# Will this change to a Trainium2 kernel pass its check?

The kernel runs 3 model parts in a row (dinov, qwen, clip) on the 8 cores of one Trainium2 chip. It is written with Tile and Bass and kept as a source tree under src/, which a build step joins into one file. The check builds it, runs it in the instruction-level simulator with the race detector on, and compares the outputs with a reference. The source before the change passes.

## The change

~~~diff
--- a/src/common/memory.py
+++ b/src/common/memory.py
@@ -17,6 +17,7 @@
     "late_next": [(64640, 78720)],
     "late_rest": [(82528, 93792)],
     "h2": [(78720, 81792), (93792, 97632)],
+    "mix_rest": [(97632, 98656)],
     "ln2": [(159360, 165440)],
     "gate": [(165440, 167360)],
     "final": [(173344, 175264), (57120, 58656)],
@@ -96,7 +97,7 @@
 PHASES = {
     "dinov, LN1": "dinov: own const w_raw w_raw_v att x_in ln1 ln1_chunk w_o",
     "dinov, attention": "dinov: own const w_hidden.0 att exps w_o",
-    "dinov, hidden tiles": "dinov: own const w_hidden late_next late_rest h2 ln2 gate w_down.0 qwen: x_in early_send early_blk start",
+    "dinov, hidden tiles": "dinov: own const w_hidden late_next late_rest h2 mix_rest ln2 gate w_down.0 qwen: x_in early_send early_blk start",
     "dinov, down": f"dinov: const late_next late_rest w_down rows final {_FIRST}",
     "dinov, down of the rest": f"dinov: const late_rest w_down rows final {_FIRST} pt first_work",
     "qwen, first attention": f"dinov: rows final {_FIRST} pt w_first",
--- a/src/dinov/attention.py
+++ b/src/dinov/attention.py
@@ -1,21 +1,21 @@
 from src.common.basics import ACTF, P
 from src.common.counting import Section
-from src.dinov.beside import normalize, project_v, turn_mix
+from src.dinov.beside import normalize, project_v, turn_mix, v2_bias
 from src.dinov.config import E, H, NT
-from src.dinov.ln1 import BIAS_V01, BIAS_V2, turn_vectors
+from src.dinov.ln1 import BIAS_V01, turn_vectors
 from src.dinov.oproj import scale_wo, turn_own_x
-from src.dinov.plan import RING, TURN_A, V2_FROM, V2_LATE, V_FIRST, WO_UNITS
-NB = NT * NT
+from src.dinov.plan import RING, TURN_A, TURN_B, V2_FROM, V2_LATE, V_FIRST, WO_UNITS
+from src.dinov.tokens import GROUP_TILES
 UB = 4
 HEAD2_BANKS = (0, 2)
 VW = E + 2
-def block_runs(b0, b1):
-    runs, b = [], b0
-    while b < b1:
-        j, i = divmod(b, NT)
-        n = min(b1 - b, NT - i)
-        runs.append((j, i * P, n * P, (b - b0) * P))
-        b += n
+def block_runs(blocks):
+    runs = []
+    for b, (j, i) in enumerate(blocks):
+        if runs and runs[-1][0] == j and runs[-1][1] + runs[-1][2] == i * P:
+            runs[-1][2] += P
+        else:
+            runs.append([j, i * P, P, b * P])
     return runs
 class Unit:
     def __init__(self, streams, heads, acc, fresh):
@@ -23,18 +23,19 @@
 def pair_units(k):
     acc_ap = lambda a: k.acc_ps[:, a // 6, (a % 6) * VW : (a % 6 + 1) * VW]
     acc = lambda half, i: ((half * NT + i) // 6, acc_ap(half * NT + i))
-    fresh = {0, 1, 2}
-    return [Unit([(k.k01, k.q01, b, min(b + UB, NB))] * 2, (0, 1), acc, fresh) for b in range(0, NB, UB)]
-def head2_units(k):
-    bank = lambda i: HEAD2_BANKS[i // 5]
-    acc = lambda half, i: (bank(i), k.acc_ps[:, bank(i), (i % 5) * VW : (i % 5 + 1) * VW])
-    n, fresh, units = (NB + 1) // 2, set(HEAD2_BANKS), []
-    for b in range(0, n, UB):
-        streams = [(k.kq2, k.qk2, b, min(b + UB, n))]
-        if n + b < NB:
-            streams.append((k.qk2, k.kq2, n + b, min(n + b + UB, NB)))
-        units.append(Unit(streams, (2, 2), acc, fresh))
-    return units
+    fresh, blocks = {0, 1, 2}, [(j, i) for j in range(NT) for i in range(NT)]
+    return [Unit([(k.k01, k.q01, blocks[b : b + UB])] * 2, (0, 1), acc, fresh) for b in range(0, len(blocks), UB)]
+def head2_units(k, group):
+    bank, tiles = HEAD2_BANKS[group], GROUP_TILES[group]
+    at = lambda i: tiles.index(i) * VW
+    acc = lambda half, i: (bank, k.acc_ps[:, bank, at(i) : at(i) + VW])
+    blocks, fresh = [(j, i) for j in range(NT) for i in tiles], {bank}
+    n = (len(blocks) + 1) // 2
+    low, high = blocks[:n], blocks[n:]
+    return [
+        Unit([(k.kq2, k.qk2, low[b : b + UB]), (k.qk2, k.kq2, high[b : b + UB])], (2, 2), acc, fresh)
+        for b in range(0, n, UB)
+    ]
 def acc_group(k, bank, c, n, mix, exact):
     src = k.acc_ps[:, bank, c * VW : (c + n) * VW].rearrange("p (i c) -> p i c", c=VW)
     return src, mix, k.mix_exact[:, exact : exact + n, :]
@@ -44,17 +45,21 @@
         h, i = divmod(a, NT)
         groups.append(acc_group(k, a // 6, a % 6, n, k.mix[:, i : i + n, h, :], a))
     return groups
-def head2_groups(k):
-    parts = ((0, 5), (5, NT - 5))
-    return [acc_group(k, b, 0, n, k.mix[:, i : i + n, 2, :], 2 * NT + i) for b, (i, n) in zip(HEAD2_BANKS, parts)]
+def head2_groups(k, group):
+    out, tiles = [], list(GROUP_TILES[group])
+    for c, i in enumerate(tiles):
+        if not c or tiles[c - 1] != i - 1:
+            n = next(n for n in range(1, NT) if tiles[c + n : c + n + 1] != [i + n])
+            out.append(acc_group(k, HEAD2_BANKS[group], c, n, k.mix[:, i : i + n, 2, :], 2 * NT + i))
+    return out
 def score_unit(k, sec, u, unit):
     s = k.score_ps[u % 2]
     sec.pe.reach(sec.exps, u - 1)
-    todo = [block_runs(b0, b1) for _, _, b0, b1 in unit.streams]
+    todo = [block_runs(blocks) for _, _, blocks in unit.streams]
     for r in range(max(map(len, todo))):
         for half, runs in enumerate(todo):
             if r < len(runs):
-                keys, queries, _, _ = unit.streams[half]
+                keys, queries, _ = unit.streams[half]
                 rows = slice(half * E, (half + 1) * E)
                 j, q0, n, off = runs[r]
                 last = k.nc.tensor.matmul(
@@ -69,25 +74,23 @@
     s, e = k.score_ps[u % 2], k.exp_ring[u % RING]
     sec.act.reach(sec.scores, u + 1)
     sec.act.reach(sec.used, u + 1 - RING)
-    n = [(b1 - b0) * P for _, _, b0, b1 in unit.streams]
-    if n[0] == n[-1] and len(n) == 2:
-        out, in_ = e[:, :, 0 : n[0]], s[:, :, 0 : n[0]]
-    else:
-        assert len(n) == 1
-        out, in_ = e[:, 0, 0 : n[0]], s[:, 0, 0 : n[0]]
+    n = [len(blocks) * P for _, _, blocks in unit.streams]
     scale = k.scale[:, 1:2] if unit.heads[0] < 2 else k.scale[:, 0:1]
-    sec.exps.mark(k.nc.scalar.activation(out, in_, ACTF.Exp, scale=scale))
+    halves = [(slice(0, 2), n[0])] if n[0] == n[1] else [(slice(h, h + 1), n[h]) for h in range(2)]
+    for half, cols in halves:
+        last = k.nc.scalar.activation(e[:, half, 0:cols], s[:, half, 0:cols], ACTF.Exp, scale=scale)
+    sec.exps.mark(last)
 def use_unit(k, sec, u, unit):
     e = k.exp_ring[u % RING]
     sec.pe.reach(sec.exps, u + 1)
-    for half, (_, _, b0, b1) in enumerate(unit.streams):
-        for b in range(b0, b1):
-            (j, i), h = divmod(b, NT), unit.heads[half]
+    for half, (_, _, blocks) in enumerate(unit.streams):
+        for b, (j, i) in enumerate(blocks):
+            h = unit.heads[half]
             sec.pe.reach(sec.stored, sec.v_job[j, h])
             bank, out = unit.acc(half, i)
             last = k.nc.tensor.matmul(
                 out,
-                e[:, half, (b - b0) * P : (b - b0 + 1) * P],
+                e[:, half, b * P : (b + 1) * P],
                 k.v[:, j, h, :],
                 start=bank in unit.fresh,
                 stop=j == NT - 1,
@@ -99,10 +102,10 @@
     tc = k.tc
     sec = Section(k, "scores", "exps", "used", "filled", "stored", "read", "mixed", "scaled")
     sec.v_job = {(t, h): 0 for t in range(V_FIRST) for h in range(H)}
-    pair, head2 = pair_units(k), head2_units(k)
-    units, n_pair = pair + head2, len(pair)
+    pair, head2 = pair_units(k), head2_units(k, 0)
+    n_pair, n_next = len(pair), len(pair) + len(head2)
+    units = pair + head2 + head2_units(k, 1)
     pair_mix = lambda i: k.mix[:, i, 0:2, :].rearrange("p h e -> p (h e)")
-    head_mix = lambda i: k.mix[:, i, 2, :]
     def jobs():
         for t in range(V_FIRST, NT):
             project_v(k, sec, t, 0, 2 if t in V2_LATE else H)
@@ -139,33 +142,36 @@
                 next(pair_normal)
             if u == n_pair + 1:
                 next(pair_normal, None)
-            if u - n_pair in TURN_A:
+            if u - n_pair == TURN_A:
                 sec.pe.reach(sec.mixed, 4)
-                peer = u - n_pair == TURN_A[1]
-                turn_mix(k, sec, pair_mix, P, peer, k.mixA, k.bias_qkv[:, BIAS_V01 : BIAS_V01 + 1])
+                for peer in (False, True):
+                    turn_mix(k, sec, pair_mix, P, peer, k.mixA, k.bias_qkv[:, BIAS_V01 : BIAS_V01 + 1])
                 mixA_job = sec.side_jobs
+            if u == n_next:
+                sec.dve.reach(sec.used, n_next)
+                for _ in normalize(k, sec, k.safe[:, 2:3], head2_groups(k, 0), False):
+                    pass
+            if u - n_next == TURN_B:
+                sec.pe.reach(sec.mixed, 5)
+                for peer in (False, True):
+                    turn_mix(k, sec, lambda i: k.mix[:, i, 2, :], E, peer, k.mixB[0], v2_bias(k), 0)
+                mixB_job = sec.side_jobs
         use_unit(k, sec, len(units) - 1, units[-1])
         assert next(todo, "over") == "over"
-        sec.pe.reach(sec.read, 4)
-        k.constants.warm_pe(5, k.acc_ps[:, 1, :])
         sec.dve.reach(sec.used, len(units))
-        for _ in normalize(k, sec, k.safe[:, 2:3], head2_groups(k), False):
+        for _ in normalize(k, sec, k.safe[:, 2:3], head2_groups(k, 1), False):
             pass
-        bias = k.bias_qkv[0:E, BIAS_V2 : BIAS_V2 + 1]
-        for peer in (False, True):
-            sec.pe.reach(sec.mixed, 5 + peer)
-            turn_mix(k, sec, head_mix, E, peer, k.mixB, bias, k.acc_ps[:, 1, :] if peer else None)
         nu = len(units)
         sec.done.when(sec.exps, nu, *k.score_ps, *k.exp_ring, k.scale)
         sec.done.when(sec.scores, n_pair, k.q01, k.k01)
         sec.done.when(sec.scores, nu, k.qk2, k.kq2)
         sec.done.when(sec.used, nu, k.v)
         sec.done.when(sec.filled, sec.last_v, k.w_qkv, k.h, k.own_x, k.vectors.rows)
-        sec.done.when(sec.filled, sec.side_jobs, k.zeros)
         sec.done.when(sec.stored, sec.last_v, k.vectors.tile, k.bo_ls, *k.x2)
         sec.done.when(sec.stored, mixA_job, k.mixA)
-        sec.done.when(sec.stored, sec.side_jobs, k.mixB, k.mix, k.side_ps, k.acc_ps, k.ident, k.bias_qkv)
-        sec.done.when(sec.read, sec.read.n)
+        sec.done.when(sec.filled, sec.side_jobs)
+        sec.done.when(sec.stored, mixB_job, k.mixB[0], k.side_ps, k.ident, k.bias_qkv)
+        sec.done.when(sec.read, sec.read.n, k.acc_ps)
         sec.done.when(sec.scaled, sec.scaled.n, *k.w.all_of(0, "w_o"), k.ls_row)
-        sec.done.when(sec.mixed, sec.mixed.n, k.inv, k.mix_exact, k.safe)
+        sec.done.when(sec.mixed, sec.mixed.n, k.inv, k.mix, k.mix_exact, k.safe)
 
--- a/src/dinov/beside.py
+++ b/src/dinov/beside.py
@@ -1,18 +1,17 @@
 from concourse import bass
 from src.common.basics import ALU, BF16, P
 from src.common.compute import turn
-from src.dinov.config import E, KT, TH, TL
-from src.dinov.ln1 import chunk_at, COL_V
+from src.common.cores import DIE
+from src.dinov.config import E, KT, TL
+from src.dinov.ln1 import BIAS_V2, chunk_at, COL_V
 from src.dinov.plan import CHUNKS, NC
-from src.dinov.tokens import by_owner
+from src.dinov.tokens import by_owner, GROUP_CHUNKS, SIZES, SPANS
 def project_v(k, sec, t, h0, n):
     nc, bank = k.nc, k.side_ps
     cols = slice(COL_V + h0 * E, COL_V + (h0 + n) * E)
     last_c = NC - 1
-    if t < last_c:
-        parts = [(slice(0, P), k.h_own[t])]
-    elif t > last_c:
-        parts = [(slice(0, P), k.h_peer[t - NC])]
+    if t != last_c:
+        parts = [(slice(0, P), k.h[:, t, :, :])]
     else:
         parts = [(slice(0, E), k.h_own[last_c]), (slice(E, P), k.h_peer[last_c])]
     def matmuls():
@@ -59,20 +58,25 @@
         nc.vector.drain()
         add(mix, exact)
         yield
-def turn_mix(k, sec, src, m, peer, dst, bias, own_bank=None):
-    nc = k.nc
+def v2_bias(k):
+    return k.bias_qkv[0:E, BIAS_V2 : BIAS_V2 + 1]
+def turn_tokens(k, src, m, peer, bank, chunks, before, n):
+    by_token = bank[0:m, 0 : DIE * n].rearrange("q (b t) -> q b t", t=n)
+    for c in chunks:
+        at = chunk_at(c, peer)
+        i, rows = at.start // P, slice(at.start % P, at.start % P + CHUNKS[c][1])
+        last = turn(k.nc, k.ident, [(by_owner(by_token, c, before), src(i)[rows])], at=rows.start)
+    return last
+def keep_tokens(k, peer, bank, m, dst, bias):
     slots = dst[:].rearrange("q (two b) -> q two b", two=2)
-    turned = (k.side_ps[:] if own_bank is None else own_bank).bitcast(BF16)
-    side = k.peer_side if peer else k.own_side
-    def matmuls():
-        by_token = turned[0:m, 0:TH].rearrange("q (b t) -> q b t", t=TL)
-        for c, (_, n) in enumerate(CHUNKS):
-            at = chunk_at(c, peer)
-            i, rows = at.start // P, slice(at.start % P, at.start % P + n)
-            last = turn(nc, k.ident, [(by_owner(by_token, c), src(i)[rows])], at=rows.start)
-        return last
-    def store():
-        out = slots[:, bass.ds(side, 1), :].rearrange("q o b -> q (o b)")
-        return nc.vector.tensor_scalar_add(out, turned[0:m, 0:TH], bias)
-    sec.side_job(matmuls, store, own_bank is not None)
+    out = slots[:, bass.ds(k.peer_side if peer else k.own_side, 1), :].rearrange("q o b -> q (o b)")
+    return k.nc.vector.tensor_scalar_add(out, bank[0:m, 0 : out.shape[1]], bias)
+def turn_mix(k, sec, src, m, peer, dst, bias, group=None):
+    bank = (k.acc_ps[:, 1, :] if peer else k.side_ps[:]).bitcast(BF16)
+    chunks = range(NC) if group is None else GROUP_CHUNKS[group]
+    before, n = (0, TL) if group is None else (SPANS[group].start, SIZES[group])
+    sec.side_job(
+        lambda: turn_tokens(k, src, m, peer, bank, chunks, before, n),
+        lambda: keep_tokens(k, peer, bank, m, dst, bias), own_bank=peer,
+    )
 
--- a/src/dinov/ln1.py
+++ b/src/dinov/ln1.py
@@ -4,9 +4,9 @@
 from src.common.constants import rows_of, Vector, VectorTable
 from src.common.cores import ARMS, Here
 from src.common.norm import normalize_rows, row_moments, rsqrt_by_exp
-from src.dinov.config import D, E, EPS, FT, KH, KT, TH
+from src.dinov.config import D, E, EPS, FT, KH, KT
 from src.dinov.plan import CHUNKS, NC
-from src.dinov.tokens import PIECES, rows_of_piece
+from src.dinov.tokens import PIECES, rows_of_piece, TILES
 def make_constants(k):
     nc, pool = k.nc, k.const_pool
     k.ident_f = pool.tile(f32(P, P), name="ident_f")
@@ -56,9 +56,8 @@
 COL_Q01, COL_QK2, COL_K01, COL_V = 0, P, 2 * P, 3 * P
 BIAS_Q01, BIAS_K01, BIAS_QK2, BIAS_V01, BIAS_V2 = range(5)
 def chunk_at(c, peer):
-    first, n = CHUNKS[c]
-    if peer:
-        first = TH if c == NC - 1 else TH + E + first
+    first, n = P * TILES[peer][c], CHUNKS[c][1]
+    first += E if peer and c == NC - 1 else 0
     return slice(first, first + n)
 def scale_weights(k, dst, src, n, js, engine):
     for j in js:
--- a/src/dinov/oproj.py
+++ b/src/dinov/oproj.py
@@ -2,10 +2,11 @@
 from src.common.basics import ACTF, ALU, BF16, P
 from src.common.compute import turn
 from src.common.norm import by_feature, by_token, centre, feature_sums, rsqrt_by_exp
-from src.dinov.config import D, KT, R
+from src.dinov.beside import keep_tokens, turn_tokens, v2_bias
+from src.dinov.config import D, E, KT, R
 from src.dinov.mlp import BOTH, gate_up_matmuls, gate_up_store, gate_up_tile, OWN, PEER, send_hidden
 from src.dinov.plan import CAST_PIECES, FPC, LN2_PIECES, LN2_STEPS, SPLIT
-from src.dinov.tokens import SIZES, SPANS
+from src.dinov.tokens import GROUP_CHUNKS, SIZES, SPANS
 def scale_wo(k, i):
     w = k.w.at(0, "w_o", i, 0, width=D)
     return k.nc.vector.tensor_tensor(out=w, in0=w, in1=k.ls_row[:], op=ALU.mult)
@@ -34,10 +35,20 @@
     return bank[:, (m - m0) * n : (m - m0 + 1) * n]
 def oproj(k, y, g, slots):
     tok = SPANS[g]
-    got = lambda s: k.gotA[:, s, tok] if s < R else k.gotB[:, 2 * (s - R), tok]
+    got = lambda s: k.gotA[:, s, tok] if s < R else k.gotB[g][:, 2 * (s - R), :]
     for m in range(KT):
         first = slots[0] == 0 and m in [m0 for _, m0 in y]
         k.w.project(k.nc, y_tile(y, m, SIZES[g]), 0, "w_o", m * P, got, slots, start=first, skip_group_check=True)
+def turn_third_heads(k, g, banks):
+    k.mixB.append(k.segment("mix_rest").tile(bf16(E, R * SIZES[g]), f"mixB{g}"))
+    for peer, bank in enumerate(banks):
+        bank = bank[:].bitcast(BF16)
+        turn_tokens(k, lambda i: k.mix[:, i, 2, :], E, peer, bank, GROUP_CHUNKS[g], SPANS[g].start, SIZES[g])
+        keep_tokens(k, peer, bank, E, k.mixB[g], v2_bias(k))
+def send_third_heads(k, g):
+    k.exchange.scatter(f"gotB{g}", k.gotB[g][0:E], k.mixB[g][:].rearrange("p (s t) -> p s t", s=R))
+def third_heads(k, g):
+    return k.nc.vector.tensor_copy(k.gotB[g][E:P, 0::2, :], k.gotB[g][0:E, 1::2, :])
 def add_residual(k, y, g):
     n = SIZES[g]
     for (bank, m0), m1 in zip(y, (y[1][1], KT)):
@@ -53,17 +64,19 @@
     y = [[(bank(0), 0), (bank(1), 6)], [(bank(2), 0), (bank(3), 6)]]
     st = [bank(4), bank(5)]
     oproj(k, y[0], 0, A)
-    oproj(k, y[1], 1, A[0:3])
+    turn_third_heads(k, 1, [bank(6), bank(7)])
+    send_third_heads(k, 1)
     oproj(k, y[0], 0, B)
     add_residual(k, y[0], 0)
     ln = ln2(k, 0, pool, st[0])
     next(ln)
-    oproj(k, y[1], 1, A[3:7])
+    oproj(k, y[1], 1, A[0:5])
     next(ln)
-    oproj(k, y[1], 1, [*A[7:], *B[0:3]])
+    third_heads(k, 1)
+    oproj(k, y[1], 1, [*A[5:], *B[0:2]])
     next(ln, None)
     start_loads(k.ln2_done)
-    oproj(k, y[1], 1, B[3:])
+    oproj(k, y[1], 1, B[2:])
     after_wo()
     add_residual(k, y[1], 1)
     ln = ln2(k, 1, pool, st[1])
--- a/src/dinov/plan.py
+++ b/src/dinov/plan.py
@@ -65,7 +65,7 @@
 RING = 6
 V2_FROM = 2
 WO_UNITS = (4, 6, 8, 10, 12, 14, 16, 23, 26, 27, 28, 29)
-TURN_A = (3, 4)
+TURN_A, TURN_B = 3, 2
 V2_LATE = (5, 6, 7, 8)
 V_FIRST = 3
 WARM, WARM_NEXT = 9, 6
--- a/src/dinov/stages.py
+++ b/src/dinov/stages.py
@@ -5,12 +5,12 @@
 from src.dinov.down import Down
 from src.dinov.guard import exact_attention
 from src.dinov.mlp import BOTH, gate_up_tile, make_residual, send_hidden, send_residual
-from src.dinov.oproj import oproj_ln2_gate_up
+from src.dinov.oproj import oproj_ln2_gate_up, send_third_heads, third_heads
 from src.dinov.plan import (
     BEHIND_ATTENTION, BEHIND_LN2, BESIDE_HIDDEN, HIDDEN_ENDS, load_list, make_weights, NC, RING, SPLIT,
 )
 from src.dinov.qk import ln1_and_qk
-from src.dinov.tokens import SIZES
+from src.dinov.tokens import SIZES, TILES
 READS = 4
 def dinov_loads(k):
     k.w = make_weights(k)
@@ -18,18 +18,20 @@
 def attention_tiles(k):
     k.const_pool = k.segment("const")
     k.x2 = [k.segment("own").tile(f32(P, KT, n), f"x2{g}") for g, n in enumerate(SIZES)]
-    k.make("own", gotA=bf16(P, R, TL), gotB=bf16(P, R, TL))
+    k.make("own", gotA=bf16(P, R, TL))
+    k.gotB = [k.segment("own").tile(bf16(P, R, n), f"gotB{g}") for g, n in enumerate(SIZES)]
     k.make("att", h=bf16(P, NT, KT, P))
     half = k.h[:, NC - 1, :, :].rearrange("p (two j) n -> p two (j n)", two=2)
     half = [half[:, i, :].rearrange("p (j n) -> p j n", n=E) for i in range(2)]
     k.h_own = [k.h[:, c, :, :] for c in range(NC - 1)] + [half[0]]
-    k.h_peer = [k.h[:, NC + c, :, :] for c in range(NC - 1)] + [half[1]]
-    k.exchange.open([k.h, k.gotA, k.gotB], kinds=NC + 2, reads=READS)
+    k.h_peer = [k.h[:, t, :, :] for t in TILES[1][: NC - 1]] + [half[1]]
+    k.exchange.open([k.h, k.gotA, k.gotB[0]], kinds=NC + 2, reads=READS)
     k.make(
         "att", w_qkv=bf16(P, KT, 3 * HD), q01=bf16(P, T), k01=bf16(P, T), qk2=bf16(P, T), kq2=bf16(P, T),
-        v=bf16(P, NT, H, VW), mix=bf16(P, NT, H, E), mixA=bf16(P, T), mixB=bf16(E, T), inv=f32(P, 2 * NT),
+        v=bf16(P, NT, H, VW), mix=bf16(P, NT, H, E), mixA=bf16(P, T), inv=f32(P, 2 * NT),
         own_x=bf16(SIZES[0], G, D), ls_row=bf16(P, D), mix_exact=bf16(P, H * NT, E),
     )
+    k.mixB = [k.segment("att").tile(bf16(E, R * SIZES[0]), "mixB0")]
     k.nc.gpsimd.memset(k.mix_exact[:], 0.0)
     k.nc.gpsimd.memset(k.v[:, :, :, E:VW], 1.0)
     k.xt = [k.segment("x_in").tile(bf16(P, D), name=f"xt{c}") for c in range(NC)]
@@ -45,10 +47,9 @@
     k.exchange.settle(k.h)
     exact_attention(k, exp_pool)
     attention_section(k)
-    by_owner = lambda mix: mix[:].rearrange("p (s t) -> p s t", s=R)
-    k.exchange.scatter("gotA", k.gotA[:], by_owner(k.mixA))
-    k.exchange.scatter("gotB", k.gotB[0:E], by_owner(k.mixB))
-    return k.nc.vector.tensor_copy(k.gotB[E:P, 0::2, :], k.gotB[0:E, 1::2, :])
+    k.exchange.scatter("gotA", k.gotA[:], k.mixA[:].rearrange("p (s t) -> p s t", s=R))
+    send_third_heads(k, 0)
+    return third_heads(k, 0)
 def open_mlp(k, next_input):
     late = [k.segment(name) for name in ("late_next", "late_rest")]
     each = lambda name, kind, where: [s.tile(kind(n), f"{name}{g}") for g, (s, n) in enumerate(zip(where, SIZES))]
@@ -56,8 +57,8 @@
     k.hid, k.hid_got = (each(name, lambda n: bf16(P, 2, FT, n), late) for name in ("hid", "hid_got"))
     k.x2h = each("x2h", lambda n: f32(P, 2, KH, n), late)
     k.next_input = next_input
-    pairs = G + len(HIDDEN_ENDS) + 3
-    landing = [*k.h2, *k.hid_got, *k.x2h, *next_input]
+    pairs = G + len(HIDDEN_ENDS) + 4
+    landing = [k.gotB[1], *k.h2, *k.hid_got, *k.x2h, *next_input]
     k.exchange.open(landing, kinds=pairs + 2, reads=pairs + 4)
 def output_projection_to_hidden(k, got_all, next_input, beside):
     k.stream.next(BEHIND_ATTENTION, after=got_all)
--- a/src/dinov/tokens.py
+++ b/src/dinov/tokens.py
@@ -7,23 +7,26 @@
 CHUNK_RUNS = (RUNS[0:2], RUNS[2:4], RUNS[4:5])
 PIECES = (
     ((4, 0, 2, 0, 64),),
+    ((4, 2, 2, 0, 64),),
     ((1, 0, 4, 0, 16), (3, 0, 4, 0, 16)),
     ((0, 0, 4, 0, 16), (2, 0, 4, 0, 16)),
-    ((4, 2, 2, 0, 64),),
     ((0, 0, 4, 16, 8), (2, 0, 4, 16, 8)),
 )
+GROUP_CHUNKS = ((2, 3, 4), (0, 1))
+TILES = ((0, 1, 2, 3, 4), (7, 8, 5, 6, 4))
+GROUP_TILES = (range(2, 7), (0, 1, 7, 8))
 _AT = [sum(n for _, n in RUNS[:i]) for i in range(len(RUNS))]
 def rows_of_piece(x, side, piece):
     run, owner, owners, first, n = piece
     row, share = RUNS[run]
     row += share * (DIE * side + owner)
     return x[row : row + share * owners, :].rearrange("(o t) d -> o t d", t=share)[:, first : first + n, :]
-def by_owner(out, c):
+def by_owner(out, c, before=0):
     runs, owner, owners, first, n = [p[0] for p in PIECES[c]], *PIECES[c][0][1:]
     mine = out[:, owner : owner + owners]
-    at = _AT[runs[0]] + first
+    at = _AT[runs[0]] + first - before
     if len(runs) == 1:
         return mine[:, :, at : at + n]
     apart = _AT[runs[1]] - _AT[runs[0]]
-    return mine[:, :, at : at + 2 * apart].rearrange("q b (r x) -> q r b x", r=2)[:, :, :, 0:n]
+    return mine[:, :, 0 : 2 * apart].rearrange("q b (r x) -> q r b x", r=2)[:, :, :, at : at + n]
 
~~~

## Review

The change splits the third head's mix into two token groups, with gotB and mixB split too and a new segment mix_rest. First question: where does src/common/memory.py place the segments, and which segment lies at 97632 to 98656?

~~~text
$ cat -n src/common/memory.py | sed -n '1,80p'
1	from src.common import layer
2	TOP = 212832
3	_PROGRAM = {"constants": [(0, 1536)]}
4	_DINOV = {
5	    "own": [(1536, 13056)],
6	    "const": [(13056, 15488)],
7	    "w_raw": [(15488, 24704)],
8	    "w_raw_v": [(27776, 32384)],
9	    "w_hidden": [(15488, 64640), (110208, 159360)],
10	    "w_o": [(175968, TOP)],
11	    "w_down": [(175968, TOP), (15488, 27776)],
12	    "att": [(64640, 139744)],
13	    "x_in": [(139744, 162400)],
14	    "ln1": [(162400, 169312)],
15	    "ln1_chunk": [(169312, 175776)],
16	    "exps": [(139744, 173696)],
17	    "late_next": [(64640, 78720)],
18	    "late_rest": [(82528, 93792)],
19	    "h2": [(78720, 81792), (93792, 97632)],
20	    "ln2": [(159360, 165440)],
21	    "gate": [(165440, 167360)],
22	    "final": [(173344, 175264), (57120, 58656)],
23	    "rows": [(52512, 57120)],
24	}
25	_QWEN = {
26	    "x_in": [(169504, 173344)],
27	    "const": [(147040, 148896), (151456, 152992)],
28	    "mask": [(148896, 151456)],
29	    "w_att": [(104032, 147040)],
30	    "w_first": [(69216, 93792)],
31	    "w_second": [(175968, 205152)],
32	    "w_down": [(169504, 175648), (9216, 27648), (166432, 169504)],
33	    "landing_a": [(1536, 9216)],
34	    "landing_b": [(158752, 166432)],
35	    "landing_last": [(205152, TOP)],
36	    "state": [(27776, 31616)],
37	    "att": [(31616, 46400)],
38	    "norm": [(46400, 48800)],
39	    "small": [(48800, 50976)],
40	    "work": [(93792, 104032)],
41	    "rope": [(152992, 155712)],
42	    "work1": [(155712, 158752)],
43	    "send": [(50976, 58656)],
44	    "hid": [(58656, 64416)],
45	    "pt": [(64416, 69216)],
46	    "send1": [(50976, 55584)],
47	    "send2": [(55584, 58656)],
48	    "recv1": [(1536, 6144)],
49	    "recv2": [(6144, 9216)],
50	    "start": [(167360, 169504)],
51	    "first_h": [(9216, 13056)],
52	    "first_work": [(69216, 76896)],
53	    "first_small": [(175264, 175648)],
54	    "early_send": [(101472, 103008)],
55	    "early_blk": [(103008, 103136)],
56	    "early_hid": [(58656, 64416)],
57	}
58	_CLIP = {
59	    "x_in": [(104032, 111712)],
60	    "w_att": [(111712, 139872)],
61	    "loads": [(139872, 143456)],
62	    "tables": [(144736, 145472)],
63	    "w_up": [(69216, 92256), (158752, 161312)],
64	    "w_down": [(175968, 196448), (145472, 148032), (61216, 63776)],
65	    "w_k_next": [(196448, 202848)],
66	    "w_up_next": [(104032, 111712), (6144, 16384), (31616, 36736)],
67	    "early_land": [(31616, 37504)],
68	    "early_keep": [(37504, 46400), (143456, 144736)],
69	    "early": [(205152, TOP), (148896, 151456), (152992, 155712)],
70	    "b_land": [(46400, 47808)],
71	    "b_keep": [(1536, 6144)],
72	    "b_part": [(52000, 54560)],
73	    "b_hid": [(58656, 61216)],
74	    "b_early": [(205152, TOP), (49440, 52000)],
75	    "b_ln": [(205152, 209504)],
76	    "c_early": [(209504, TOP)],
77	    "keep": [(16384, 27776), (171552, 175968), (148032, 158752), (202848, 205152)],
78	    "temp": [
79	        (54560, 58656), (27776, 31616), (93792, 104032), (64416, 67488), (161312, 171552), (205152, TOP),
80	        (49440, 52000), (63776, 64416), (67488, 69216), (47808, 49440),
~~~

memory.py lines 12, 17, 18 and 19 place att at 64640 to 139744, with late_next, late_rest and h2 over its start; mix_rest likewise falls inside att. The second half of w_hidden, line 9, begins at 110208, also inside att. The open hazard: k.mix, read later now, against tiles placed over att. In which order does src/dinov/stages.py open these tiles?

~~~text
$ cat -n src/dinov/stages.py | sed -n '1,80p'
1	from src.common.arena import bf16, f32
2	from src.common.basics import ENG, P
3	from src.dinov.attention import attention_section, UB, VW
4	from src.dinov.config import D, E, FT, G, H, HD, KH, KT, NT, R, T, TL
5	from src.dinov.down import Down
6	from src.dinov.guard import exact_attention
7	from src.dinov.mlp import BOTH, gate_up_tile, make_residual, send_hidden, send_residual
8	from src.dinov.oproj import oproj_ln2_gate_up
9	from src.dinov.plan import (
10	    BEHIND_ATTENTION, BEHIND_LN2, BESIDE_HIDDEN, HIDDEN_ENDS, load_list, make_weights, NC, RING, SPLIT,
11	)
12	from src.dinov.qk import ln1_and_qk
13	from src.dinov.tokens import SIZES
14	READS = 4
15	def dinov_loads(k):
16	    k.w = make_weights(k)
17	    return load_list(k)
18	def attention_tiles(k):
19	    k.const_pool = k.segment("const")
20	    k.x2 = [k.segment("own").tile(f32(P, KT, n), f"x2{g}") for g, n in enumerate(SIZES)]
21	    k.make("own", gotA=bf16(P, R, TL), gotB=bf16(P, R, TL))
22	    k.make("att", h=bf16(P, NT, KT, P))
23	    half = k.h[:, NC - 1, :, :].rearrange("p (two j) n -> p two (j n)", two=2)
24	    half = [half[:, i, :].rearrange("p (j n) -> p j n", n=E) for i in range(2)]
25	    k.h_own = [k.h[:, c, :, :] for c in range(NC - 1)] + [half[0]]
26	    k.h_peer = [k.h[:, NC + c, :, :] for c in range(NC - 1)] + [half[1]]
27	    k.exchange.open([k.h, k.gotA, k.gotB], kinds=NC + 2, reads=READS)
28	    k.make(
29	        "att", w_qkv=bf16(P, KT, 3 * HD), q01=bf16(P, T), k01=bf16(P, T), qk2=bf16(P, T), kq2=bf16(P, T),
30	        v=bf16(P, NT, H, VW), mix=bf16(P, NT, H, E), mixA=bf16(P, T), mixB=bf16(E, T), inv=f32(P, 2 * NT),
31	        own_x=bf16(SIZES[0], G, D), ls_row=bf16(P, D), mix_exact=bf16(P, H * NT, E),
32	    )
33	    k.nc.gpsimd.memset(k.mix_exact[:], 0.0)
34	    k.nc.gpsimd.memset(k.v[:, :, :, E:VW], 1.0)
35	    k.xt = [k.segment("x_in").tile(bf16(P, D), name=f"xt{c}") for c in range(NC)]
36	    k.make("x_in", ln1_row=bf16(1, 2, D), bias_row=bf16(1, 3, HD))
37	def norm_and_attention(k):
38	    k.nc.scalar.preload_act_table_set("natural_log_exp_and_others")
39	    attention_tiles(k)
40	    ln1_and_qk(k)
41	    exp_pool, ps = k.segment("exps"), k.rotations("att")
42	    k.exp_ring = [exp_pool.tile(bf16(P, 2, UB * P), name=f"exp{i}") for i in range(RING)]
43	    k.score_ps = [ps.tile(f32(P, 2, 512), name=f"score{i}") for i in range(2)]
44	    k.acc_ps, k.side_ps = ps.tile(f32(P, 3, 512), name="acc"), ps.tile(f32(P, 512), name="side")
45	    k.exchange.settle(k.h)
46	    exact_attention(k, exp_pool)
47	    attention_section(k)
48	    by_owner = lambda mix: mix[:].rearrange("p (s t) -> p s t", s=R)
49	    k.exchange.scatter("gotA", k.gotA[:], by_owner(k.mixA))
50	    k.exchange.scatter("gotB", k.gotB[0:E], by_owner(k.mixB))
51	    return k.nc.vector.tensor_copy(k.gotB[E:P, 0::2, :], k.gotB[0:E, 1::2, :])
52	def open_mlp(k, next_input):
53	    late = [k.segment(name) for name in ("late_next", "late_rest")]
54	    each = lambda name, kind, where: [s.tile(kind(n), f"{name}{g}") for g, (s, n) in enumerate(zip(where, SIZES))]
55	    k.h2 = each("h2", lambda n: bf16(P, 2, KT, n), [k.segment("h2")] * 2)
56	    k.hid, k.hid_got = (each(name, lambda n: bf16(P, 2, FT, n), late) for name in ("hid", "hid_got"))
57	    k.x2h = each("x2h", lambda n: f32(P, 2, KH, n), late)
58	    k.next_input = next_input
59	    pairs = G + len(HIDDEN_ENDS) + 3
60	    landing = [*k.h2, *k.hid_got, *k.x2h, *next_input]
61	    k.exchange.open(landing, kinds=pairs + 2, reads=pairs + 4)
62	def output_projection_to_hidden(k, got_all, next_input, beside):
63	    k.stream.next(BEHIND_ATTENTION, after=got_all)
64	    beside.run("V")
65	    open_mlp(k, next_input)
66	    start_loads = lambda after: k.stream.next(BEHIND_LN2, after=after)
67	    after_wo = lambda: k.stream.next(3)
68	    ln_pool, gpool, ps = k.segment("ln2"), k.segment("gate"), k.rotations("mlp")
69	    with k.tc.manual_schedule(engines={ENG.PE, ENG.Activation, ENG.DVE, ENG.SP}):
70	        oproj_ln2_gate_up(k, ln_pool, gpool, ps, start_loads, after_wo)
71	        for f in range(SPLIT, FT):
72	            for g in range(G):
73	                gate_up_tile(k, f, g, BOTH, gpool, ps.tile(f32(P, 512), name=f"b{2 * (f % 4) + g}"))
74	            if f in HIDDEN_ENDS:
75	                send_hidden(k, *HIDDEN_ENDS[f])
76	            if f == FT - 2:
77	                make_residual(k)
78	            beside.at(BESIDE_HIDDEN, f - FT)
79	            if f == SPLIT:
80	                k.stream.next()
~~~

stages.py makes mix in att after h, w_qkv, q01, k01, qk2, kq2 and v, and open_mlp opens a new exchange round before oproj. What are the constants in src/dinov/config.py that fix offsets?

~~~text
$ grep -rnE '=|def ' src/dinov/config.py
3:R = 8
4:T = 1152
5:NT = T // P
6:D = 1536
7:KT = D // P
8:H = 3
9:E = 64
10:HD = H * E
11:F = 4096
12:TH = T // 2
13:TL = T // R
14:G = 2
15:FH = F // 2
16:FT = FH // P
17:DH = D // 2
18:KH = DH // P
19:EPS = 1e-6
20:ALL_AXES = ("core_a", "core_b", "hbm")
22:    name = "dinov"
23:def dinov_spec() -> dict[str, tuple]:
24:    by_head = (None, ALL_AXES)
~~~

The changed PIECES tuple is indexed by chunk number, so the chunks of the plan matter. What do CHUNKS, NC, the loads and the unit plans in src/dinov/plan.py say?

~~~text
$ cat -n src/dinov/plan.py | sed -n '1,80p'
1	from concourse import bass
2	from src.common.basics import P
3	from src.common.stream import Load
4	from src.common.weights import by_partition, by_tile, cuts, grid, Weights
5	from src.dinov.config import D, DH, E, FH, FT, HD, KT, R
6	from src.dinov.tokens import CHUNK_RUNS
7	CHUNKS = ((0, P), (P, P), (2 * P, P), (3 * P, P), (4 * P, E))
8	NC = len(CHUNKS)
9	FC = 512
10	FPC = FC // P
11	NFC = FH // FC
12	DR = 8
13	_PIECES = {
14	    "w_q": grid(cuts(KT, KT), cuts(HD, HD)),
15	    "w_k": grid(cuts(KT, KT), cuts(HD, HD)),
16	    "w_v": grid(cuts(KT, KT), cuts(HD, HD)),
17	    "w_o": grid([*cuts(R, 1), (R, 2), (R + 2, 2)], cuts(D, D)),
18	    "w_gate": grid(cuts(KT, 3), cuts(FH, FC)),
19	    "w_up": grid(cuts(KT, 3), cuts(FH, FC)),
20	    "w_down": grid(cuts(2 * FT, DR), cuts(DH, DH)),
21	}
22	_SEGMENTS = {"w_q": "w_raw", "w_k": "w_raw", "w_v": "w_raw_v", "w_gate": "w_hidden", "w_up": "w_hidden"}
23	def make_weights(k):
24	    def parts(_, name, piece, tile):
25	        ((r, n), (c, cols)), source = piece, k.ins[name]
26	        if name in ("w_q", "w_k", "w_v"):
27	            return [(tile[:], by_partition(source, r, n))]
28	        if name == "w_o" and r < R:
29	            return [(tile[:, 0, :], source[:, :].rearrange("(r s) n -> s r n", s=HD)[0:P, r, :])]
30	        if name == "w_o":
31	            pair = source[:, :].rearrange("(m two s) n -> two s m n", s=HD, two=2)
32	            return [(tile[i * E : (i + 1) * E], pair[i, P:HD, r - R : r - R + 2, :]) for i in range(2)]
33	        if name == "w_down":
34	            half, row = divmod(r * P, FH)
35	            side = k.sync_own_side if half == 0 else k.sync_peer_side
36	            return [(tile[:], source[bass.ds(side * FH + row, n * P), :].rearrange("(j p) n -> p j n", p=P))]
37	        return [(tile[:], by_tile(source, r, n, slice(c, c + cols)))]
38	    return Weights(_PIECES, lambda name, *_: k.segment(_SEGMENTS.get(name, name)), parts)
39	def _own_rows_load(k):
40	    def parts(tile):
41	        for g, runs in enumerate((CHUNK_RUNS[0] + CHUNK_RUNS[1], CHUNK_RUNS[2])):
42	            at = 0
43	            for first, n in runs:
44	                yield tile[at : at + n, g, :], k.ins["x"][bass.ds(k.sync_pid * n + first, n), :]
45	                at += n
46	    return Load("own x", lambda: k.own_x, lambda tile: [*parts(tile)])
47	def _output_scale_load(k):
48	    return Load("ls_a", lambda: k.ls_row, lambda tile: [(tile[:], k.ins["ls_a"][:].partition_broadcast(P))], 2)
49	BESIDE_ATTENTION, BEHIND_ATTENTION, BEHIND_LN2 = 2 + 10 + 14, 2, 16
50	def load_list(k):
51	    block = lambda c, way: k.w.loads(0, "w_gate", "w_up", columns=(c * FC, FC), under_way=way)
52	    late, down = (1, 3, 4, 4), (4, 5, 6, None)
53	    hidden = [*block(0, 5), *block(1, 5)]
54	    return [
55	        *k.w.loads(0, "w_q", "w_k", "w_v"),
56	        _own_rows_load(k), _output_scale_load(k),
57	        *(k.w.load(0, "w_o", i, 2 if i < 3 else 3) for i in range(len(_PIECES["w_o"]))),
58	        *hidden[:-2], *(k.w.load(0, "w_up", i, 2) for i in (6, 7)),
59	        *(
60	            load for i, (c, name) in enumerate(((2, "w_gate"), (2, "w_up"), (3, "w_gate"), (3, "w_up")))
61	            for load in k.w.loads(0, name, columns=(c * FC, FC), under_way=late[i])
62	        ),
63	        *(k.w.load(0, "w_down", i, down[i]) for i in range(len(down))),
64	    ]
65	RING = 6
66	V2_FROM = 2
67	WO_UNITS = (4, 6, 8, 10, 12, 14, 16, 23, 26, 27, 28, 29)
68	TURN_A = (3, 4)
69	V2_LATE = (5, 6, 7, 8)
70	V_FIRST = 3
71	WARM, WARM_NEXT = 9, 6
72	HIDDEN_ENDS = {11: (8, 12), 13: (12, 14), 15: (14, 16)}
73	BESIDE_HIDDEN = {-4: "L L L"}
74	CAST_PIECES = (slice(0, 7), slice(7, KT))
75	LN2_PIECES = (slice(0, 7), slice(7, KT))
76	LN2_STEPS = (1, 3, 5)
77	SPLIT = 8
~~~

plan.py gave the chunks, the loads and the old TURN_A; with the diff, run 4 becomes chunks 0 and 1. How does the old attention.py order PSUM bank reads and head 2 units?

~~~text
$ cat -n src/dinov/attention.py | sed -n '20,99p'
20	class Unit:
21	    def __init__(self, streams, heads, acc, fresh):
22	        self.streams, self.heads, self.acc, self.fresh = streams, heads, acc, fresh
23	def pair_units(k):
24	    acc_ap = lambda a: k.acc_ps[:, a // 6, (a % 6) * VW : (a % 6 + 1) * VW]
25	    acc = lambda half, i: ((half * NT + i) // 6, acc_ap(half * NT + i))
26	    fresh = {0, 1, 2}
27	    return [Unit([(k.k01, k.q01, b, min(b + UB, NB))] * 2, (0, 1), acc, fresh) for b in range(0, NB, UB)]
28	def head2_units(k):
29	    bank = lambda i: HEAD2_BANKS[i // 5]
30	    acc = lambda half, i: (bank(i), k.acc_ps[:, bank(i), (i % 5) * VW : (i % 5 + 1) * VW])
31	    n, fresh, units = (NB + 1) // 2, set(HEAD2_BANKS), []
32	    for b in range(0, n, UB):
33	        streams = [(k.kq2, k.qk2, b, min(b + UB, n))]
34	        if n + b < NB:
35	            streams.append((k.qk2, k.kq2, n + b, min(n + b + UB, NB)))
36	        units.append(Unit(streams, (2, 2), acc, fresh))
37	    return units
38	def acc_group(k, bank, c, n, mix, exact):
39	    src = k.acc_ps[:, bank, c * VW : (c + n) * VW].rearrange("p (i c) -> p i c", c=VW)
40	    return src, mix, k.mix_exact[:, exact : exact + n, :]
41	def pair_groups(k):
42	    groups = []
43	    for a, n in ((0, 6), (12, 6), (6, 3), (9, 3)):
44	        h, i = divmod(a, NT)
45	        groups.append(acc_group(k, a // 6, a % 6, n, k.mix[:, i : i + n, h, :], a))
46	    return groups
47	def head2_groups(k):
48	    parts = ((0, 5), (5, NT - 5))
49	    return [acc_group(k, b, 0, n, k.mix[:, i : i + n, 2, :], 2 * NT + i) for b, (i, n) in zip(HEAD2_BANKS, parts)]
50	def score_unit(k, sec, u, unit):
51	    s = k.score_ps[u % 2]
52	    sec.pe.reach(sec.exps, u - 1)
53	    todo = [block_runs(b0, b1) for _, _, b0, b1 in unit.streams]
54	    for r in range(max(map(len, todo))):
55	        for half, runs in enumerate(todo):
56	            if r < len(runs):
57	                keys, queries, _, _ = unit.streams[half]
58	                rows = slice(half * E, (half + 1) * E)
59	                j, q0, n, off = runs[r]
60	                last = k.nc.tensor.matmul(
61	                    s[:, half, off : off + n],
62	                    keys[rows, j * P : (j + 1) * P],
63	                    queries[rows, q0 : q0 + n],
64	                    start=True,
65	                    stop=True,
66	                )
67	    sec.scores.mark(last)
68	def exp_unit(k, sec, u, unit):
69	    s, e = k.score_ps[u % 2], k.exp_ring[u % RING]
70	    sec.act.reach(sec.scores, u + 1)
71	    sec.act.reach(sec.used, u + 1 - RING)
72	    n = [(b1 - b0) * P for _, _, b0, b1 in unit.streams]
73	    if n[0] == n[-1] and len(n) == 2:
74	        out, in_ = e[:, :, 0 : n[0]], s[:, :, 0 : n[0]]
75	    else:
76	        assert len(n) == 1
77	        out, in_ = e[:, 0, 0 : n[0]], s[:, 0, 0 : n[0]]
78	    scale = k.scale[:, 1:2] if unit.heads[0] < 2 else k.scale[:, 0:1]
79	    sec.exps.mark(k.nc.scalar.activation(out, in_, ACTF.Exp, scale=scale))
80	def use_unit(k, sec, u, unit):
81	    e = k.exp_ring[u % RING]
82	    sec.pe.reach(sec.exps, u + 1)
83	    for half, (_, _, b0, b1) in enumerate(unit.streams):
84	        for b in range(b0, b1):
85	            (j, i), h = divmod(b, NT), unit.heads[half]
86	            sec.pe.reach(sec.stored, sec.v_job[j, h])
87	            bank, out = unit.acc(half, i)
88	            last = k.nc.tensor.matmul(
89	                out,
90	                e[:, half, (b - b0) * P : (b - b0 + 1) * P],
91	                k.v[:, j, h, :],
92	                start=bank in unit.fresh,
93	                stop=j == NT - 1,
94	                skip_group_check=True,
95	            )
96	            unit.fresh.discard(bank)
97	    sec.used.mark(last)
98	def attention_section(k):
99	    tc = k.tc
~~~

Bank reads and side jobs are driven in attention_section. Where do the waits on read, used and mixed stand in the loop, and what does the run after the last unit wait for?

~~~text
$ cat -n src/dinov/attention.py | sed -n '98,172p'
98	def attention_section(k):
99	    tc = k.tc
100	    sec = Section(k, "scores", "exps", "used", "filled", "stored", "read", "mixed", "scaled")
101	    sec.v_job = {(t, h): 0 for t in range(V_FIRST) for h in range(H)}
102	    pair, head2 = pair_units(k), head2_units(k)
103	    units, n_pair = pair + head2, len(pair)
104	    pair_mix = lambda i: k.mix[:, i, 0:2, :].rearrange("p h e -> p (h e)")
105	    head_mix = lambda i: k.mix[:, i, 2, :]
106	    def jobs():
107	        for t in range(V_FIRST, NT):
108	            project_v(k, sec, t, 0, 2 if t in V2_LATE else H)
109	            yield
110	        turn_vectors(k, sec)
111	        yield
112	        yield from turn_own_x(k, sec)
113	        for t in V2_LATE:
114	            project_v(k, sec, t, 2, 1)
115	            yield
116	        sec.last_v = sec.side_jobs
117	    with tc.tile_critical(name="attention", done=sec.done.table):
118	        todo = jobs()
119	        score_unit(k, sec, 0, units[0])
120	        score_unit(k, sec, 1, units[1])
121	        next(todo)
122	        for u, unit in enumerate(units):
123	            exp_unit(k, sec, u, unit)
124	            sec.pe.reach(sec.exps, u + 1)
125	            if u + 2 < len(units):
126	                score_unit(k, sec, u + 2, units[u + 2])
127	            if u % 2 or u >= n_pair - V2_FROM:
128	                next(todo, None)
129	            if u in WO_UNITS:
130	                sec.scaled.mark(scale_wo(k, WO_UNITS.index(u)))
131	            if u < n_pair:
132	                use_unit(k, sec, u, unit)
133	            elif u > n_pair:
134	                sec.pe.reach(sec.read, 2)
135	                use_unit(k, sec, u - 1, units[u - 1])
136	            if u == n_pair - 1:
137	                sec.dve.reach(sec.used, n_pair)
138	                pair_normal = normalize(k, sec, k.safe[:, 3:4], pair_groups(k), True)
139	                next(pair_normal)
140	            if u == n_pair + 1:
141	                next(pair_normal, None)
142	            if u - n_pair in TURN_A:
143	                sec.pe.reach(sec.mixed, 4)
144	                peer = u - n_pair == TURN_A[1]
145	                turn_mix(k, sec, pair_mix, P, peer, k.mixA, k.bias_qkv[:, BIAS_V01 : BIAS_V01 + 1])
146	                mixA_job = sec.side_jobs
147	        use_unit(k, sec, len(units) - 1, units[-1])
148	        assert next(todo, "over") == "over"
149	        sec.pe.reach(sec.read, 4)
150	        k.constants.warm_pe(5, k.acc_ps[:, 1, :])
151	        sec.dve.reach(sec.used, len(units))
152	        for _ in normalize(k, sec, k.safe[:, 2:3], head2_groups(k), False):
153	            pass
154	        bias = k.bias_qkv[0:E, BIAS_V2 : BIAS_V2 + 1]
155	        for peer in (False, True):
156	            sec.pe.reach(sec.mixed, 5 + peer)
157	            turn_mix(k, sec, head_mix, E, peer, k.mixB, bias, k.acc_ps[:, 1, :] if peer else None)
158	        nu = len(units)
159	        sec.done.when(sec.exps, nu, *k.score_ps, *k.exp_ring, k.scale)
160	        sec.done.when(sec.scores, n_pair, k.q01, k.k01)
161	        sec.done.when(sec.scores, nu, k.qk2, k.kq2)
162	        sec.done.when(sec.used, nu, k.v)
163	        sec.done.when(sec.filled, sec.last_v, k.w_qkv, k.h, k.own_x, k.vectors.rows)
164	        sec.done.when(sec.filled, sec.side_jobs, k.zeros)
165	        sec.done.when(sec.stored, sec.last_v, k.vectors.tile, k.bo_ls, *k.x2)
166	        sec.done.when(sec.stored, mixA_job, k.mixA)
167	        sec.done.when(sec.stored, sec.side_jobs, k.mixB, k.mix, k.side_ps, k.acc_ps, k.ident, k.bias_qkv)
168	        sec.done.when(sec.read, sec.read.n)
169	        sec.done.when(sec.scaled, sec.scaled.n, *k.w.all_of(0, "w_o"), k.ls_row)
170	        sec.done.when(sec.mixed, sec.mixed.n, k.inv, k.mix_exact, k.safe)
~~~

The loop in attention.py calls project_v, turn_mix and normalize. What do those in src/dinov/beside.py wait for and mark, in which order?

~~~text
$ cat -n src/dinov/beside.py | sed -n '1,80p'
1	from concourse import bass
2	from src.common.basics import ALU, BF16, P
3	from src.common.compute import turn
4	from src.dinov.config import E, KT, TH, TL
5	from src.dinov.ln1 import chunk_at, COL_V
6	from src.dinov.plan import CHUNKS, NC
7	from src.dinov.tokens import by_owner
8	def project_v(k, sec, t, h0, n):
9	    nc, bank = k.nc, k.side_ps
10	    cols = slice(COL_V + h0 * E, COL_V + (h0 + n) * E)
11	    last_c = NC - 1
12	    if t < last_c:
13	        parts = [(slice(0, P), k.h_own[t])]
14	    elif t > last_c:
15	        parts = [(slice(0, P), k.h_peer[t - NC])]
16	    else:
17	        parts = [(slice(0, E), k.h_own[last_c]), (slice(E, P), k.h_peer[last_c])]
18	    def matmuls():
19	        for j in range(KT):
20	            for rows, h in parts:
21	                last = nc.tensor.matmul(
22	                    bank[rows, 0 : n * E], h[:, j, :], k.w_qkv[:, j, cols], start=j == 0, stop=j == KT - 1
23	                )
24	        return last
25	    def store():
26	        return nc.vector.tensor_copy(
27	            k.v[:, t, h0 : h0 + n, 0:E], bank[:, 0 : n * E].rearrange("p (h e) -> p h e", e=E)
28	        )
29	    sec.side_job(matmuls, store)
30	    for h in range(h0, h0 + n):
31	        sec.v_job[t, h] = sec.side_jobs
32	def normalize(k, sec, safe, groups, read_all_first):
33	    nc, ats, at = k.nc, [], 0
34	    for acc, _, _ in groups:
35	        nc.vector.reciprocal(k.inv[:, at : at + acc.shape[1]], acc[:, :, E])
36	        ats.append(at)
37	        at += acc.shape[1]
38	    nc.vector.drain()
39	    def divide(at, acc, mix):
40	        n = acc.shape[1]
41	        inv = k.inv[:, at : at + n].unsqueeze(2).to_broadcast([P, n, E])
42	        sec.read.mark(
43	            nc.vector.scalar_tensor_tensor(
44	                out=mix, in0=acc[:, :, 0:E], scalar=safe, in1=inv, op0=ALU.mult, op1=ALU.mult
45	            )
46	        )
47	    def add(mix, exact):
48	        sec.mixed.mark(nc.vector.tensor_tensor(out=mix, in0=mix, in1=exact, op=ALU.add))
49	    if read_all_first:
50	        for at, (acc, mix, _) in zip(ats, groups):
51	            divide(at, acc, mix)
52	        yield
53	        nc.vector.drain()
54	        for _, mix, exact in groups:
55	            add(mix, exact)
56	        return
57	    for at, (acc, mix, exact) in zip(ats, groups):
58	        divide(at, acc, mix)
59	        nc.vector.drain()
60	        add(mix, exact)
61	        yield
62	def turn_mix(k, sec, src, m, peer, dst, bias, own_bank=None):
63	    nc = k.nc
64	    slots = dst[:].rearrange("q (two b) -> q two b", two=2)
65	    turned = (k.side_ps[:] if own_bank is None else own_bank).bitcast(BF16)
66	    side = k.peer_side if peer else k.own_side
67	    def matmuls():
68	        by_token = turned[0:m, 0:TH].rearrange("q (b t) -> q b t", t=TL)
69	        for c, (_, n) in enumerate(CHUNKS):
70	            at = chunk_at(c, peer)
71	            i, rows = at.start // P, slice(at.start % P, at.start % P + n)
72	            last = turn(nc, k.ident, [(by_owner(by_token, c), src(i)[rows])], at=rows.start)
73	        return last
74	    def store():
75	        out = slots[:, bass.ds(side, 1), :].rearrange("q o b -> q (o b)")
76	        return nc.vector.tensor_scalar_add(out, turned[0:m, 0:TH], bias)
77	    sec.side_job(matmuls, store, own_bank is not None)
~~~

The change places group 1's third head turn in oproj.py. What do the old lines of src/dinov/oproj.py do with banks, engines and pool tiles around it?

~~~text
$ cat -n src/dinov/oproj.py | sed -n '1,80p'
1	from src.common.arena import bf16, f32
2	from src.common.basics import ACTF, ALU, BF16, P
3	from src.common.compute import turn
4	from src.common.norm import by_feature, by_token, centre, feature_sums, rsqrt_by_exp
5	from src.dinov.config import D, KT, R
6	from src.dinov.mlp import BOTH, gate_up_matmuls, gate_up_store, gate_up_tile, OWN, PEER, send_hidden
7	from src.dinov.plan import CAST_PIECES, FPC, LN2_PIECES, LN2_STEPS, SPLIT
8	from src.dinov.tokens import SIZES, SPANS
9	def scale_wo(k, i):
10	    w = k.w.at(0, "w_o", i, 0, width=D)
11	    return k.nc.vector.tensor_tensor(out=w, in0=w, in1=k.ls_row[:], op=ALU.mult)
12	def turn_own_x(k, sec):
13	    nc = k.nc
14	    for g, n in enumerate(SIZES):
15	        turned = k.side_ps[:].bitcast(BF16)[:, 0 : KT * n].rearrange("p (m t) -> p m t", t=n)
16	        matmuls = lambda: turn(
17	            nc, k.ident, ((turned[:, m, :], k.own_x[0:n, g, m * P : (m + 1) * P]) for m in range(KT))
18	        )
19	        def store():
20	            if g == 0:
21	                nc.vector.drain()
22	                nc.vector.tensor_mul(k.bo_ls[:], k.vector("b_o"), k.vector("ls_a"))
23	                nc.vector.drain()
24	            return nc.vector.tensor_tensor(
25	                out=k.x2[g][:],
26	                in0=turned,
27	                in1=k.bo_ls[:].unsqueeze(2).to_broadcast([P, KT, n]),
28	                op=ALU.add,
29	            )
30	        sec.side_job(matmuls, store)
31	        yield
32	def y_tile(y, m, n):
33	    bank, m0 = next(part for part in reversed(y) if part[1] <= m)
34	    return bank[:, (m - m0) * n : (m - m0 + 1) * n]
35	def oproj(k, y, g, slots):
36	    tok = SPANS[g]
37	    got = lambda s: k.gotA[:, s, tok] if s < R else k.gotB[:, 2 * (s - R), tok]
38	    for m in range(KT):
39	        first = slots[0] == 0 and m in [m0 for _, m0 in y]
40	        k.w.project(k.nc, y_tile(y, m, SIZES[g]), 0, "w_o", m * P, got, slots, start=first, skip_group_check=True)
41	def add_residual(k, y, g):
42	    n = SIZES[g]
43	    for (bank, m0), m1 in zip(y, (y[1][1], KT)):
44	        k.nc.vector.tensor_tensor(
45	            out=k.x2[g][:, m0:m1],
46	            in0=bank[:, 0 : (m1 - m0) * n].rearrange("p (m t) -> p m t", t=n),
47	            in1=k.x2[g][:, m0:m1],
48	            op=ALU.add,
49	        )
50	def oproj_ln2_gate_up(k, pool, gpool, ps, start_loads, after_wo):
51	    A, B = range(R), range(R, R + R // 2)
52	    bank = lambda i: ps.tile(f32(P, 512), name=f"b{i}")
53	    y = [[(bank(0), 0), (bank(1), 6)], [(bank(2), 0), (bank(3), 6)]]
54	    st = [bank(4), bank(5)]
55	    oproj(k, y[0], 0, A)
56	    oproj(k, y[1], 1, A[0:3])
57	    oproj(k, y[0], 0, B)
58	    add_residual(k, y[0], 0)
59	    ln = ln2(k, 0, pool, st[0])
60	    next(ln)
61	    oproj(k, y[1], 1, A[3:7])
62	    next(ln)
63	    oproj(k, y[1], 1, [*A[7:], *B[0:3]])
64	    next(ln, None)
65	    start_loads(k.ln2_done)
66	    oproj(k, y[1], 1, B[3:])
67	    after_wo()
68	    add_residual(k, y[1], 1)
69	    ln = ln2(k, 1, pool, st[1])
70	    next(ln)
71	    held = []
72	    for f in range(SPLIT):
73	        if f % 3 == 0:
74	            room = bank((6, 7, 0)[f // 3])
75	        n = SIZES[0]
76	        at = (f % 3) * 2 * n
77	        accs = room[:, at : at + n], room[:, at + n : at + 2 * n]
78	        gate_up_matmuls(k, f, 0, OWN, accs, (f % 3 == 0, False))
79	        held.append(accs)
80	        if f in LN2_STEPS:
~~~

The scatter of gotB1 and the opening with pairs plus 2 kinds depend on the exchange class. In which files of src are open, scatter, settle, kinds and reads used or defined?

~~~text
$ grep -rnE 'def (open|scatter|settle|send|swap|pair|close)|exchange\.|kinds|reads' src
src/qwen/stages.py:38:    k.exchange.arrived("x0", [handed[0][:]])
src/qwen/stages.py:39:    k.exchange.open([handed[1], k.kv, *k.yrecv, *k.hall, k.late_all], kinds=14, reads=7)
src/qwen/stages.py:40:def open_mlps(k):
src/qwen/stages.py:43:    k.exchange.open([k.kv, k.hp, *k.yrecv, *k.hall, k.recv, *also], kinds=20, reads=7)
src/qwen/stages.py:46:        "L": k.load_next, "X1": lambda: k.exchange.arrived("x1", [k.xin[1][1][:]]),
src/qwen/stages.py:82:    return {"Y": lambda: k.exchange.to_rank0(*next(pieces)), "S": lambda: k.exchange.store(*next(stores))}
src/qwen/stages.py:90:def send_rows_cost(join=False, **more):
src/qwen/stages.py:92:def last_mlp(k, next_input, landing, kinds, named, beside):
src/qwen/stages.py:103:    k.exchange.open([*received, k.obuf[0], *k.next_input.tiles, *landing], kinds=9 + kinds, reads=10)
src/qwen/stages.py:117:        k.exchange.to_rank0(a.output_rows())
src/qwen/stages.py:133:        "AA": lambda: k.exchange.store(a.output_rows()),
src/qwen/down.py:20:            self.k.exchange.settle(self.p.send)
src/qwen/down.py:39:    p.k.exchange.scatter(kind, p.recv[:, :, cols], p.send[:, :, cols])
src/qwen/first.py:107:        self.k.exchange.spread(f"kv{self.x}", self.kv.rearrange("p d c t -> p d (c t)"))
src/qwen/project.py:28:        k.exchange.settle(k.hs)
src/qwen/project.py:42:        k.exchange.gather("late", k.late_all[:], k.late[:])
src/qwen/project.py:54:    def swap_h(self):
src/qwen/project.py:55:        self.k.exchange.swap("h", (self.h_peer, self.h_own))
src/qwen/project.py:66:        self.k.exchange.settle(self.k.kv)
src/qwen/project.py:91:        self.k.exchange.spread(f"kv{self.x}", self.kv.rearrange("p d c t -> p d (c t)"))
src/qwen/project.py:116:            k.exchange.settle(k.ysend)
src/qwen/project.py:120:        k.exchange.swap(f"y{x}{h}", (k.yrecv[x][:, cols], k.ysend[:, cols]))
src/qwen/gate.py:21:    k.exchange.gather(kind, k.hall[x][:, :, cols], flat[:, cols])
src/schedule.py:35:        landing, kinds = make_early_tiles(clip)
src/schedule.py:37:        run_clip(clip, rows, qwen, last_mlp(qwen, rows, landing, kinds, steps, BESIDE_LAST_MLP))
src/common/stream.py:36:    def close(self):
src/common/counting.py:41:def fill_and_copy(k, name, jobs, reads, writes):
src/common/counting.py:48:    done.when(section.filled, n, *reads)
src/common/exchange.py:24:    def open(self, landing, kinds, reads):
src/common/exchange.py:28:            replica_groups=EVERYONE, shared_outs=landing, sems=kinds + reads, alternate_barrier_sems=True
src/common/exchange.py:32:        self._arrival_sems, self._read_sems = sorted(self.cc.sems[:kinds], key=longest_ago), list(self.cc.sems[kinds:])
src/common/exchange.py:33:        self._kinds, self._reading, self._due, self._rows = {}, [], {}, set()
src/common/exchange.py:34:    def close(self):
src/common/exchange.py:38:            rows = [self._kinds[kind] for kind in self._rows]
src/common/exchange.py:41:            self.cc, self._before = None, [sem.sem.num for sem in self._kinds.values()]
src/common/exchange.py:43:        if kind not in self._kinds:
src/common/exchange.py:44:            assert self._arrival_sems, f"{kind} is one kind too many, besides {[*self._kinds]}"
src/common/exchange.py:45:            self._kinds[kind] = self._arrival_sems.pop(0)
src/common/exchange.py:46:        return self._kinds[kind]
src/common/exchange.py:47:    def settle(self, *tiles, kind=None, left=0):
(95 lines in all)
~~~

With widths from stages.py, mix starts near 118912, inside w_hidden's second range, and mix_rest falls on w_qkv, 92288 to 106112. Both reuses depend on release order. How does src/common/exchange.py assign semaphores and wait?

~~~text
$ cat -n src/common/exchange.py | sed -n '1,80p'
1	import contextlib
2	import numpy as np
3	from concourse import bass
4	from src.common.basics import ENG, N_CORES
5	from src.common.cores import (
6	    ALL_ENGINES, ARMS, by_route, CROSS_DIE, DIE, die_of, engine_count, EVERYONE, Here, mates, SAME_DIE,
7	)
8	class _Read:
9	    def __init__(self, kind, sem, counts, sources):
10	        self.kind, self.sem, self.counts, self.sources = kind, sem, counts, sources
11	def arrivals(transfers):
12	    counts = [0] * N_CORES
13	    for core in range(N_CORES):
14	        for mask, pieces in transfers(core):
15	            for to in {t for _, _, targets in pieces for t in targets}:
16	                counts[to] += engine_count(mask)
17	    return counts
18	class Exchange:
19	    def __init__(self, tc):
20	        self.tc, self.nc = tc, tc.nc
21	        self._block = contextlib.ExitStack()
22	        self.cc = None
23	        self._before = []
24	    def open(self, landing, kinds, reads):
25	        self.close()
26	        landing = [t if isinstance(t, bass.AP) else t[:] for t in landing]
27	        block = self.tc.collective(
28	            replica_groups=EVERYONE, shared_outs=landing, sems=kinds + reads, alternate_barrier_sems=True
29	        )
30	        self.cc = self._block.enter_context(block)
31	        longest_ago = lambda sem: self._before.index(sem.sem.num) if sem.sem.num in self._before else -1
32	        self._arrival_sems, self._read_sems = sorted(self.cc.sems[:kinds], key=longest_ago), list(self.cc.sems[kinds:])
33	        self._kinds, self._reading, self._due, self._rows = {}, [], {}, set()
34	    def close(self):
35	        if self.cc is not None:
36	            assert not self._due, f"not waited for: {[*self._due]}"
37	            self.settle()
38	            rows = [self._kinds[kind] for kind in self._rows]
39	            self.cc.settled([sem for sem in self.cc.sems if not any(sem is other for other in rows)])
40	            self._block.close()
41	            self.cc, self._before = None, [sem.sem.num for sem in self._kinds.values()]
42	    def _arrival(self, kind):
43	        if kind not in self._kinds:
44	            assert self._arrival_sems, f"{kind} is one kind too many, besides {[*self._kinds]}"
45	            self._kinds[kind] = self._arrival_sems.pop(0)
46	        return self._kinds[kind]
47	    def settle(self, *tiles, kind=None, left=0):
48	        names = {t[:].tensor.name for t in tiles}
49	        chosen = [
50	            r for r in self._reading
51	            if (names and any(s.tensor.name in names for s in r.sources)) or (kind is not None and r.kind == kind)
52	        ]
53	        if not tiles and kind is None:
54	            chosen = self._reading[: len(self._reading) - left]
55	        wait = lambda read, core: self.cc.wait_inc(
56	            read.sem, read.counts[core], acquire_for_writing=read.sources, block_collective=True
57	        )
58	        uneven = [r for r in chosen if len(set(r.counts)) > 1]
59	        for read in chosen:
60	            if read not in uneven:
61	                wait(read, 0)
62	        for arm in self.tc.SwitchCoreId([ENG.Pool], n=ARMS) if uneven else ():
63	            for read in uneven:
64	                if read.counts[Here(arm).core]:
65	                    wait(read, Here(arm).core)
66	        self._read_sems += [r.sem for r in chosen]
67	        self._reading = [r for r in self._reading if r not in chosen]
68	    def _local(self, kind, counts, sources):
69	        if not self._read_sems:
70	            self.settle(left=len(self._reading) - 1)
71	        read = _Read(kind, self._read_sems.pop(0), counts, sources)
72	        self._reading.append(read)
73	        return read.sem
74	    def _broadcast(self, kind, dst, src, **pattern):
75	        sem = self._arrival(kind)
76	        local = self._local(kind, [self.nc.gpsimd.remote_dma_broadcast_local_sem_inc] * N_CORES, [src])
77	        inc = self.cc.remote_dma_broadcast_einops(dst, src, remote_sem=sem, local_sem=local, **pattern)
78	        self.cc.wait_inc(sem, inc, acquire=[dst])
79	    def gather(self, kind, dst, src):
80	        self._broadcast(kind, dst, src, repeat="R p f -> S p R f")
~~~

TILES renumbers the peer's chunks, so each user of the old numbering matters. stages.py takes ln1_and_qk from src/dinov/qk.py. How does src/dinov/qk.py place and copy each peer chunk?

~~~text
$ cat -n src/dinov/qk.py | sed -n '1,80p'
1	from src.common.arena import bf16, f32
2	from src.common.basics import ACTF, ALU, P
3	from src.common.compute import accumulate
4	from src.dinov.config import E, HD, KT, T
5	from src.dinov.guard import Judge, make_guard_constants, squares
6	from src.dinov.ln1 import (
7	    BIAS_K01, BIAS_Q01, BIAS_QK2, BIAS_V01, BIAS_V2, Chunk, chunk_at, COL_K01, COL_Q01, COL_QK2, COL_V, finish_bias,
8	    load_rows, load_vectors, load_x, make_constants, project_bias, scale_weights, store_ln1_params, turn_ln1_params,
9	)
10	from src.dinov.plan import BESIDE_ATTENTION, NC, V_FIRST, WARM, WARM_NEXT
11	def project_to(k, acc, what, h):
12	    at = {"q01": COL_Q01, "k01": COL_K01, "qk2": COL_QK2}[what]
13	    return accumulate(k.nc, acc, ((k.w_qkv[:, j, at : at + P], h[:, j, :]) for j in range(KT)))
14	def swap_head2(k):
15	    nc, lo, hi = k.nc, slice(0, E), slice(E, P)
16	    nc.vector.tensor_copy(k.kq2[hi, :], k.qk2[lo, :])
17	    return nc.vector.tensor_copy(k.kq2[lo, 0 : NC * P], k.qk2[hi, 0 : NC * P])
18	class Projection:
19	    def __init__(self, k, what, c, peer, ps):
20	        self.k, self.what, self.tok = k, what, chunk_at(c, peer)
21	        self.acc = ps.tile(f32(P, 512), name=what)[:, 0 : self.tok.stop - self.tok.start]
22	        project_to(k, self.acc, what, (k.h_peer if peer else k.h_own)[c])
23	    def store(self):
24	        k = self.k
25	        bias, dst = {"q01": (BIAS_Q01, k.q01), "k01": (BIAS_K01, k.k01), "qk2": (BIAS_QK2, k.qk2)}[self.what]
26	        bias = k.bias_qkv[:, bias : bias + 1]
27	        k.nc.scalar.activation(dst[:, self.tok], self.acc, ACTF.Identity, bias=bias)
28	def project(k, what, c, peer, ps):
29	    Projection(k, what, c, peer, ps).store()
30	def project_pair(k, c, peer, ps):
31	    for what in ("q01", "k01"):
32	        project(k, what, c, peer, ps)
33	def ln1_and_qk(k):
34	    tc, nc = k.tc, k.nc
35	    k.bias_qkv = k.const_pool.tile(f32(P, 5), name="bias_qkv")
36	    squares_pool, pool = k.segment("ln1"), k.segment("ln1_chunk")
37	    turn_ps = qk_ps = k.rotations("ln1")
38	    with tc.manual_schedule():
39	        sq = {n: squares_pool.tile(bf16(P, T), name=f"sq_{n}") for n in ("q01", "k01", "qk2")}
40	        load_x(k, [0])
41	        load_rows(k)
42	        k.stream.next()
43	        load_x(k, [1])
44	        k.stream.next()
45	        load_x(k, [2])
46	        make_constants(k)
47	        make_guard_constants(k)
48	        raw_q, raw_k = (k.w.tiles[0, name, 0][:] for name in ("w_q", "w_k"))
49	        own_bias = lambda i, a, b: k.bias_row[:, i, a:b]
50	        k.constants.warm_pe(WARM, qk_ps.tile(f32(P, 512), name="q01")[:])
51	        params = qk_ps.tile(f32(P, 512), name="k01")
52	        turn_ln1_params(k, params)
53	        k.constants.warm_pe(WARM_NEXT, qk_ps.tile(f32(P, 512), name="q01")[:])
54	        chunks = [Chunk(k, c, pool, turn_ps) for c in range(NC)]
55	        chunks[0].moments()
56	        chunks[0].scale()
57	        store_ln1_params(k, params)
58	        chunks[0].normalize()
59	        chunks[0].turn()
60	        chunks[0].store_a()
61	        scaled = scale_weights(k, COL_Q01, raw_q, HD, range(KT), nc.vector)
62	        load_x(k, [3, 4], after=scaled)
63	        chunks[0].store_b(on_act=True)
64	        chunks[0].send()
65	        k.bias_ps = qk_ps.tile(f32(P, 512), name="qk2")
66	        project_bias(k, BIAS_Q01, 0, raw_q[:, :, 0:P], own_bias(0, 0, P))
67	        q_first = Projection(k, "q01", 0, False, qk_ps)
68	        chunks[1].moments()
69	        scale_weights(k, COL_K01, raw_k, P, range(0, 5), nc.scalar)
70	        chunks[1].scale()
71	        scale_weights(k, COL_K01, raw_k, P, range(5, KT), nc.scalar)
72	        project_bias(k, BIAS_K01, 0, raw_k[:, :, 0:P], own_bias(1, 0, P))
73	        project_bias(k, BIAS_QK2, 0, raw_q[:, :, P:HD], own_bias(0, P, HD))
74	        project_bias(k, BIAS_QK2, E, raw_k[:, :, P:HD], own_bias(1, P, HD))
75	        chunks[1].normalize()
76	        chunks[1].turn()
77	        chunks[2].moments(range(0, 2))
78	        chunks[1].store_a()
79	        chunks[1].store_b()
80	        chunks[1].send()
~~~

qk.py copies kq2 keys for columns 0 to 640, and with j at most 4 in both new low streams (22//5 and 17//4) that suffices. exchange.py settles unread sources only in settle, which close calls, and _local too when no read semaphore is left. Hazard: mixB1's pending read against tiles over 97632; the qwen work segment of memory.py covers 93792 to 104032, which includes mix_rest. qwen/stages.py line 39 opens the next exchange and so closes the second one. What stands around it, before the new exchange opens?

~~~text
$ cat -n src/qwen/stages.py | sed -n '14,62p'
14	from src.qwen.steps import mlp, steps_of
15	def qwen_input(program):
16	    segment = program.arena.segment("qwen.x_in")
17	    return [segment.tile(bf16(P, KT // 2, PAIR), name=f"xin{x}") for x in range(2)]
18	def start_qwen(k, made, handed, rows_before):
19	    k.rows_before = rows_before
20	    k.xin = [*zip(made, handed)]
21	    side = k.program.pid_dve % 2
22	    k.first_tile = [k.nc.vector.snap(KT // 2 * s) for s in (side, 1 - side)]
23	    k.obuf = [k.nc.dram_tensor(f"obuf{x}", [OWN, 7 * D], BF16).ap() for x in range(2)]
24	    k.rope, k.work1, k.work, k.small = (k.segment(name) for name in ("rope", "work1", "work", "small"))
25	    both = lambda segment, name, kind: [k.segment(segment).tile(kind, name=f"{name}{x}") for x in range(2)]
26	    k.xt = both("state", "xt", f32(P, KT, OWN))
27	    k.qt = both("att", "qt", bf16(P, HCOLS + 8))
28	    k.yrecv = both("att", "yrecv", bf16(P, OCOLS))
29	    k.hall = [k.segment(f"landing_{'ab'[x]}").tile(bf16(P, N_CORES, OCOLS), name=f"hall{x}") for x in range(2)]
30	    k.make(
31	        "att", kv=bf16(P, 2, 4, 2, PAIR), vb=bf16(P, 2 * CHUNK),
32	        vt=bf16(P, 5, P), mix=bf16(P, HCOLS), ysend=bf16(P, OCOLS),
33	    )
34	    k.h_first = both("first_h", "h_first", bf16(P, 2, KT, OWN))
35	    k.make("norm", hs=bf16(P, KT, OWN), late=f32(P, OWN), late_all=f32(P, N_CORES, OWN))
36	    for x in range(2):
37	        k.nc.vector.memset(k.qt[x][:], 0.0)
38	    k.exchange.arrived("x0", [handed[0][:]])
39	    k.exchange.open([handed[1], k.kv, *k.yrecv, *k.hall, k.late_all], kinds=14, reads=7)
40	def open_mlps(k):
41	    k.make("att", hp=bf16(P, 2, 2, KT, OWN))
42	    also = [ap for part in k.rows_before for ap in part.landing]
43	    k.exchange.open([k.kv, k.hp, *k.yrecv, *k.hall, k.recv, *also], kinds=20, reads=7)
44	def first_attention(k, before):
45	    named = {f"D.{name}": step for name, step in before.items()} | {
46	        "L": k.load_next, "X1": lambda: k.exchange.arrived("x1", [k.xin[1][1][:]]),
47	        "CA": lambda: make_rope_tables(k, 0), "CB": lambda: make_rope_tables(k, 1),
48	        "V0": lambda: spread_vectors(k, 0), "V1": lambda: spread_vectors(k, 1), "MK": lambda: make_masks(k),
49	    }
50	    k.keep_rows = before["K"]
51	    named |= {f"W{n}": lambda n=n: warm_up(k, n) for n in range(1, 10)}
52	    att = [FirstAttention(k, x) for x in range(2)]
53	    for x, prefix in enumerate("AB"):
54	        norm = (Norm if x else LateNorm)(k, x, "g_m", 0, k.hs[:], f"m0{x}")
55	        k.b_steps = steps_of(att[x], norm)
56	        named |= {f"{prefix}.{name}": step for name, step in k.b_steps.items()}
57	    Steps(named).run(FIRST)
58	def first_mlps(k, named, third):
59	    def beside(layer, x, attention):
60	        reduces = {f"R{i}": (lambda i=i: reduce_down(passes[layer, x], 4 * i, 4 * i + 4)) for i in range(2)}
61	        return attention | {"wl": lambda: join_last_columns(k, layer), "L": k.load_next} | reduces
62	    def second_attention(x):
~~~

qwen/stages.py shows the order of arrival and opening. start_qwen line 34 makes h_first at 9216 to 13056, over gotB[1], before line 39 closes the exchange in which gotB[1] is landing. So gotB[1] under h_first is weighed as likely harmless, not closed. The run is to answer: does the changed kernel pass?

## Verdict

1. The change renumbers chunks, splits head 2 into tiles 2 to 6 and 0, 1, 7, 8, and sends the second group's third head inside the output projection.
2. PSUM: group 0 uses acc bank 0, group 1 bank 2; reach(read, 2) covers both, since pair_groups reads banks 0 and 2 first. Bank 1 is filled after mixed 4, and again after mixed 5, which DVE marks after the store of mixA.
3. kq2's lower half holds keys of tiles 0 to 4 (qk.py line 17); low streams reach j = 22//5 = 4 and 17//4 = 4.
4. Jobs: 13 side jobs end by unit 22, before unit 24 turns mixA, so last_v is set.
5. mix lies near 118912, under the second range of w_hidden. Its 16 loads follow start_loads, after turn_third_heads; the two earlier loads fill the first range.
6. mixB1 at 97632 lies over w_qkv, finished with last_v, and its pending read is settled at the close in qwen/stages.py line 39; the work segment is handed out just before, and no tile from it was seen ahead of that close.
7. Kinds grow by one for the scatter of gotB1.
8. Open: h_first is made over gotB[1] before that close. This is likely harmless, so the kernel likely passes.

Forecast: passes.

## The check

~~~text
tile_stack_dinov_qwen_clip.py: 50 modules, 4309 lines
Relative error of output 0 in the simulator: 2.993e-03
Relative error of output 1 in the simulator: 6.163e-03
Relative error of output 2 in the simulator: 6.211e-03
1 passed
~~~

## What the pass rests on

The run answered the question: the changed kernel passes, with relative errors of 2.993e-03, 6.163e-03 and 6.211e-03. What happens when the wait on mixed 5, ahead of the turn of group 0's third head, is taken away and nothing else is altered?

In attention_section, PE turns tiles 2 to 6 of k.mix[:, i, 2, :] at unit n_next + 2, while DVE writes them in normalize, at unit n_next, by a divide and an add that marks mixed 5. The wait on mixed 5 is what orders the two. The first turn's side job waits for stored, which counts jobs up to the stores of mixA, marked before that normalize; reach(read, 2) is met by the pair groups. Without the wait, PE's reads of mix stand unordered against DVE's writes, and the race detector should report it.

~~~diff
--- a/src/dinov/attention.py
+++ b/src/dinov/attention.py
@@ -152,7 +152,6 @@
                 for _ in normalize(k, sec, k.safe[:, 2:3], head2_groups(k, 0), False):
                     pass
             if u - n_next == TURN_B:
-                sec.pe.reach(sec.mixed, 5)
                 for peer in (False, True):
                     turn_mix(k, sec, lambda i: k.mix[:, i, 2, :], E, peer, k.mixB[0], v2_bias(k), 0)
                 mixB_job = sec.side_jobs
~~~

The build likely succeeds, and the simulator should stop with a RaceCondition on mix, between the DVE add or divide in normalize and a PE transpose in turn_tokens.

~~~text
tile_stack_dinov_qwen_clip.py: 50 modules, 4308 lines
E   concourse.bass_interp.WorkerRaceCondition: Worker process crashed during simulation: 1 (exit code 1), 2 (exit code 1), 3 (exit code 1), 4 (exit code 1), 5 (exit code 1), 6 (exit code 1), 7 (exit code 1), 8 (exit code 1)
E   Worker 1 raised bass_rust.RaceCondition: Single-core race (core 0)
E   READ(mix_122) without proper synchronization with prior op WRITE(mix_122) which is DVE instruction #128, but this READ is only synchronized with DVE instructions through #123.
E   Prior Instruction I-3596 : DVE TensorTensor out=[dt.bfloat16@mix_122_set+512:[[1728, 128], [192, 5], [1, 64]]] in=[dt.bfloat16@mix_122_set+512:[[1728, 128], [192, 5], [1, 64]], dt.bfloat16@mix_exact_127_set+1280:[[1728, 128], [1, 320]]] op=AluOpType.add  update:S[mixed]++1 layer=timed_kernel
E   Current Instruction I-3630 :  PE Matmult wait:S[stored]>=15 out=[dt.bfloat16@side_2852_set+24:[[1024, 64], [40, 2], [80, 4], [1, 16]]] in=[dt.bfloat16@ident_101_set:[[128, 128], [1, 128]], dt.bfloat16@mix_122_set+512:[[1728, 128], [1, 64]]] start_tensor_calc=True stop_tensor_calc=True is_transpose=True tile_size=(128, 64) tile_position=(0, 0)  layer=timed_kernel
E   Prior WRITE AP: PhysicalAccessPattern(ap=[[1728, 128], [192, 5], [1, 64]], offset=512, dtype=dt.bfloat16, dynamic_ap_info=None, memref='mix_122', memsetref='mix_122_set', shape_register=None, bass_ap=None)
E   Current READ AP: PhysicalAccessPattern(ap=[[1728, 128], [1, 64]], offset=512, dtype=dt.bfloat16, dynamic_ap_info=None, memref='mix_122', memsetref='mix_122_set', shape_register=None, bass_ap=None)
E   Shadow view of prior WRITE:1107
E   Shadow view of current READ:1109
E   Prior Instruction Traceback:
E     File "test_sim_stack_dinov_qwen_clip.py", line 1161, in test_tile_stack_dinov_qwen_clip
E       _rtest()
E     File "test_sim_stack_dinov_qwen_clip.py", line 867, in test_tile_stack_dinov_qwen_clip
E       _ret = tile_stack_dinov_qwen_clip_kernel(tc, ins, outs)
E     File "src/main.py:13, in tile_stack_dinov_qwen_clip_kernel
E       schedule__run_program(common_layer__Program(tc, stack), {layer: of_layer(layer) for layer in ("dinov", "qwen", "clip")}, outs)
E     File "src/schedule.py:22, in schedule__run_program
E       got_all = dinov_stages__norm_and_attention(dinov)
E     File "src/dinov/stages.py:49, in dinov_stages__norm_and_attention
E       dinov_attention__attention_section(k)
E     File "src/dinov/attention.py:152, in dinov_attention__attention_section
E       for _ in dinov_beside__normalize(k, sec, k.safe[:, 2:3], dinov_attention__head2_groups(k, 0), False):
E     File "src/dinov/beside.py:59, in dinov_beside__normalize
E       add(mix, exact)
E     File "src/dinov/beside.py:47, in add
E       sec.mixed.mark(nc.vector.tensor_tensor(out=mix, in0=mix, in1=exact, op=common_basics__ALU.add))
E   Current Instruction Traceback:
E     File "test_sim_stack_dinov_qwen_clip.py", line 1161, in test_tile_stack_dinov_qwen_clip
E       _rtest()
E     File "test_sim_stack_dinov_qwen_clip.py", line 867, in test_tile_stack_dinov_qwen_clip
E       _ret = tile_stack_dinov_qwen_clip_kernel(tc, ins, outs)
E     File "src/main.py:13, in tile_stack_dinov_qwen_clip_kernel
E       schedule__run_program(common_layer__Program(tc, stack), {layer: of_layer(layer) for layer in ("dinov", "qwen", "clip")}, outs)
E     File "src/schedule.py:22, in schedule__run_program
E       got_all = dinov_stages__norm_and_attention(dinov)
E     File "src/dinov/stages.py:49, in dinov_stages__norm_and_attention
E       dinov_attention__attention_section(k)
E     File "src/dinov/attention.py:156, in dinov_attention__attention_section
E       dinov_beside__turn_mix(k, sec, lambda i: k.mix[:, i, 2, :], dinov_config__E, peer, k.mixB[0], dinov_beside__v2_bias(k), 0)
E     File "src/dinov/beside.py:78, in dinov_beside__turn_mix
...
E     File "src/common/compute.py:12, in common_compute__turn
E       last = nc.tensor.transpose(dst, src, ident[rows, rows])
E   caused by RuntimeError: in instruction I-3630: OpDebugInfo(OpDebugInfoData { op_name: None, tensorizer_id: None, filename: Some("tile_stack_dinov_qwen_clip.py"), lineno: Some(1057), bass_funcname: Some("common_compute__turn"), kernel_name: Some("test_tile_stack_dinov_qwen_clip:timed_kernel"), 
E   (The other workers' errors are in this exception's `raised`, and on stderr.)
1 failed
~~~

## Why

In src/dinov/attention.py, DVE's normalize of group 0 ends with an add into k.mix that marks the semaphore mixed, and PE waits for mixed 5 before turn_mix transposes that group's third head. With this wait the changed kernel passed. With the wait alone removed, worker 1 raised RaceCondition: the transpose waited for stored 15 and was synchronized with DVE only through #123, while the add was #128. These runs do not isolate the bank reuse, the placement of mixB1, the transposes in src/dinov/oproj.py, or h_first over gotB[1].

In the source before the change and in the version that passed, PE's transposes of the third head in attention_section follow a wait on mixed; where that wait was removed, the wait on stored did not cover DVE's add.

Read before the verdict: src/common/memory.py:1-80, src/dinov/stages.py:1-80, src/dinov/plan.py:1-80, src/dinov/attention.py:20-99, src/dinov/attention.py:98-172, src/dinov/beside.py:1-80, src/dinov/oproj.py:1-80, src/common/exchange.py:1-80, src/dinov/qk.py:1-80, src/qwen/stages.py:14-62.
